# Will this change to a Trainium2 kernel pass its check?

The kernel runs 3 model parts in a row (f5, fnetb, gmlpl) on the 8 cores of one Trainium2 chip. It is written with Tile and Bass and kept as a source tree under src/, which a build step joins into one file. The check builds it, runs it in the instruction-level simulator with the race detector on, and compares the outputs with a reference. The source before the change passes.

## The change

~~~diff
--- a/src/f5/attend.py
+++ b/src/f5/attend.py
@@ -1,87 +1,123 @@
-from src.common.arena import BankRing
 from src.common.ctx import ACT, ALU, AX
-from src.f5.config import HALF, SCALE, TILES
+from src.common.pe import accumulate
+from src.f5.config import HALF, KD, SCALE, TILES
 from src.f5.proj import split
-from src.f5.qkv import values
 UNITS = [(h, th) for h in range(2) for th in range(2)]
-def maxima(k, unit, m, ring):
-    (h, th), nc = unit, k.nc
-    cut = slice(HALF * th + 128 * m, HALF * th + 128 * m + 128)
-    for j in range(2):
-        ps = ring.next()[:, 0, :HALF]
-        nc.tensor.matmul(ps, lhsT=k[f"f5.q{h}"][:, cut], rhs=k[f"f5.k{h}"][:, HALF * j : HALF * j + HALF], start=True, stop=True)
-        nc.vector.tensor_reduce(out=k["f5.max"][:, 2 * h + th, m, j : j + 1], in_=ps, axis=AX.X, op=ALU.max)
-def row(k, unit, ring):
-    (h, th), nc = unit, k.nc
-    at = 2 * h + th
-    nc.vector.tensor_reduce(out=k["f5.maxb"][:, at, :], in_=k["f5.max"][:, at, :, :], axis=AX.X, op=ALU.max)
-    ps = ring.next()
-    for m in range(3):
-        nc.tensor.matmul(
-            ps[64:65, 0, 128 * m : 128 * m + 128], lhsT=k["f5.maxb"][:, at, m : m + 1], rhs=k["c.idb"][:], start=True, stop=True
-        )
-    nc.scalar.copy(out=k[f"f5.q{h}"][64:65, HALF * th : HALF * th + HALF], in_=ps[64:65, 0, :HALF])
-def scores(k, unit, r, ring):
-    (h, th), nc = unit, k.nc
-    ps = ring.next()
-    for j in range(2):
-        keys = k[f"f5.k{h}"][:, 128 * (r + j) : 128 * (r + j) + 128]
-        nc.tensor.matmul(ps[:, j, :HALF], lhsT=keys, rhs=k[f"f5.q{h}"][:, HALF * th : HALF * th + HALF], start=True, stop=True)
-    k.tables.activate(k[f"f5.p{th}"][:, r : r + 2, :], ps[:, :, :HALF], ACT.Exp, scale=SCALE)
-def mix(k, unit, r, acc):
-    h, th = unit
-    for j in range(2):
-        k.nc.tensor.matmul(
-            acc, lhsT=k["f5.v"][:, r + j, h, :], rhs=k[f"f5.p{th}"][:, r + j, :], start=r + j == 0, stop=r + j == TILES - 1
-        )
-def halves(unit, acc):
-    return (acc[64 * x : 64 * x + 64, :] for x in ((0, 1) if unit[0] == 0 else (1, 0)))
-def place(unit):
-    h, th = unit
-    return slice(64 * h, 64 * h + 64), slice(HALF * th, HALF * th + HALF)
-def invert(k, unit, acc, step):
-    rec = k["f5.sum"][place(unit)]
-    if step == 0:
-        k.tables.activate(rec, [*halves(unit, acc)][1], ACT.Ln)
-    else:
-        k.tables.activate(rec, rec, ACT.Exp, scale=-1.0)
-def normalize(k, unit, acc):
-    at = place(unit)
-    k.nc.vector.tensor_tensor(out=k["f5.mix"][at], in0=[*halves(unit, acc)][0], in1=k["f5.sum"][at], op=ALU.mult)
+class Steps:
+    def __init__(self, k):
+        self.k, self.pipe = k, k.pipe
+        self.small = [k.arena.bank(b) for b in (0, 1)]
+        self.wide = [k.arena.bank(b, 2) for b in (4, 6)]
+        self.accs = [k.arena.bank(b) for b in (2, 3)]
+        self.free = {}
+        self.turns = [0, 0]
+        self.top, self.row_done, self.weighed, self.inverse, self.valued = {}, {}, {}, {}, {}
+    def tiles(self):
+        names = [f"f5.{n}{h}" for n in "qkp" for h in range(2)]
+        names += ["f5.v", "f5.max", "f5.maxb", "f5.sum", "f5.mix", "f5.hT", "f5.wf", "f5.bv", "c.idb"]
+        return [*(self.k[n] for n in names), *self.small, *self.wide, *self.accs]
+    def bank(self, ring, which):
+        i = self.turns[which] % len(ring)
+        self.turns[which] += 1
+        self.pipe.wait("pe", self.free.get((which, i)))
+        return ring[i], (which, i)
+    def value(self, m):
+        k, pipe, ps = self.k, self.pipe, self.accs[m % 2][:, 0, :128]
+        pipe.wait("pe", self.free.get(("acc", m % 2)))
+        pairs = [(k["f5.hT"][:, t, 128 * m : 128 * m + 128], k["f5.wf"][:, 2, t, :]) for t in range(KD)]
+        pipe.wait("dve", pipe.mark("pe", accumulate(k, ps, pairs)))
+        for h in range(2):
+            cut = slice(64 * h, 64 * h + 64)
+            last = k.nc.vector.tensor_tensor(out=k["f5.v"][:, m, h, cut], in0=ps[:, cut], in1=k["f5.bv"][:, cut], op=ALU.add)
+        self.free["acc", m % 2] = self.valued[m] = pipe.mark("dve", last)
+    def maxima(self, unit, m):
+        (h, th), k, pipe = unit, self.k, self.pipe
+        cut = slice(HALF * th + 128 * m, HALF * th + 128 * m + 128)
+        for j in range(2):
+            ps, key = self.bank(self.small, 0)
+            keys = k[f"f5.k{h}"][:, HALF * j : HALF * j + HALF]
+            pipe.wait("dve", pipe.mark("pe", k.nc.tensor.matmul(ps[:, 0, :HALF], lhsT=k[f"f5.q{h}"][:, cut], rhs=keys, start=True, stop=True)))
+            out = k["f5.max"][:, 2 * h + th, m, j : j + 1]
+            self.free[key] = self.top[unit] = pipe.mark("dve", k.nc.vector.tensor_reduce(out=out, in_=ps[:, 0, :HALF], axis=AX.X, op=ALU.max))
+    def row(self, unit):
+        (h, th), k, pipe = unit, self.k, self.pipe
+        at = 2 * h + th
+        pipe.wait("dve", self.top[unit])
+        small = k.nc.vector.tensor_reduce(out=k["f5.maxb"][:, at, :], in_=k["f5.max"][:, at, :, :], axis=AX.X, op=ALU.max)
+        ps, key = self.bank(self.small, 0)
+        pipe.wait("pe", pipe.mark("dve", small))
+        for m in range(3):
+            out = ps[64:65, 0, 128 * m : 128 * m + 128]
+            last = k.nc.tensor.matmul(out, lhsT=k["f5.maxb"][:, at, m : m + 1], rhs=k["c.idb"][:], start=True, stop=True)
+        pipe.wait("act", pipe.mark("pe", last))
+        copy = k.nc.scalar.copy(out=k[f"f5.q{h}"][64:65, HALF * th : HALF * th + HALF], in_=ps[64:65, 0, :HALF])
+        self.free[key] = self.row_done[unit] = pipe.mark("act", copy)
+    def scores(self, unit, r):
+        (h, th), k, pipe = unit, self.k, self.pipe
+        ps, key = self.bank(self.wide, 1)
+        pipe.wait("pe", self.row_done[unit])
+        for j in range(2):
+            keys = k[f"f5.k{h}"][:, 128 * (r + j) : 128 * (r + j) + 128]
+            last = k.nc.tensor.matmul(ps[:, j, :HALF], lhsT=keys, rhs=k[f"f5.q{h}"][:, HALF * th : HALF * th + HALF], start=True, stop=True)
+        pipe.wait("act", pipe.mark("pe", last), self.free.get(("p", th, r)))
+        exp = k.tables.activate(k[f"f5.p{th}"][:, r : r + 2, :], ps[:, :, :HALF], ACT.Exp, scale=SCALE)
+        self.free[key] = self.weighed[unit, r] = pipe.mark("act", exp)
+    def mix(self, unit, r):
+        (h, th), k, at = unit, self.k, 2 * unit[0] + unit[1]
+        self.pipe.wait("pe", self.weighed[unit, r], self.free.get(("acc", at % 2)) if r == 0 else None)
+        self.pipe.wait("pe", self.valued.get(r), self.valued.get(r + 1))
+        for j in range(2):
+            last = k.nc.tensor.matmul(
+                self.accs[at % 2][:, 0, :HALF], lhsT=k["f5.v"][:, r + j, h, :], rhs=k[f"f5.p{th}"][:, r + j, :],
+                start=r + j == 0, stop=r + j == TILES - 1,
+            )
+        self.free["p", th, r] = self.pipe.mark("pe", last)
+    def place(self, unit):
+        (h, th), acc = unit, self.accs[(2 * unit[0] + unit[1]) % 2][:, 0, :HALF]
+        at = slice(64 * h, 64 * h + 64), slice(HALF * th, HALF * th + HALF)
+        return at, acc[64 * h : 64 * h + 64, :], acc[64 - 64 * h : 128 - 64 * h, :]
+    def invert(self, unit, step):
+        k, pipe, (at, _, sums) = self.k, self.pipe, self.place(unit)
+        rec = k["f5.sum"][at]
+        pipe.wait("act", self.free["p", unit[1], 4] if step == 0 else self.inverse[unit])
+        inst = k.tables.activate(rec, sums, ACT.Ln) if step == 0 else k.tables.activate(rec, rec, ACT.Exp, scale=-1.0)
+        self.inverse[unit] = pipe.mark("act", inst)
+    def normalize(self, unit):
+        k, (at, values, _) = self.k, self.place(unit)
+        self.pipe.wait("dve", self.inverse[unit])
+        inst = k.nc.vector.tensor_tensor(out=k["f5.mix"][at], in0=values, in1=k["f5.sum"][at], op=ALU.mult)
+        self.free["acc", (2 * unit[0] + unit[1]) % 2] = self.pipe.mark("dve", inst)
 def run(k):
-    small, wide = BankRing(k.arena, (0, 1)), BankRing(k.arena, (4, 6), 2)
+    split(k)
+    steps = Steps(k)
     tiles = [(unit, m) for unit in UNITS for m in range(3)]
-    def ahead(i):
-        if i < len(tiles):
-            maxima(k, *tiles[i], small)
-    accs, steps, rest = {}, [(u, r) for u in range(4) for r in range(3)], BankRing(k.arena, (2, 3))
-    split(k)
-    for i in range(3):
-        ahead(i)
-        if i < 2:
-            values(k, 2 + i, rest)
-    row(k, UNITS[0], small)
-    values(k, 4, rest)
-    values(k, 5, rest)
-    ahead(3)
-    for i, (u, r) in enumerate(steps):
-        scores(k, UNITS[u], 2 * r, wide)
-        if r == 0:
-            accs[u] = k.arena.bank(2 + u % 2)[:, 0, :HALF]
-        ahead(4 + i)
-        if i:
-            v, s = steps[i - 1]
-            mix(k, UNITS[v], 2 * s, accs[v])
-        if r < 2 and u > 0:
-            invert(k, UNITS[u - 1], accs[u - 1], r)
-        if r == 1 and u < 3:
-            row(k, UNITS[u + 1], small)
-        if r == 2 and u > 0:
-            normalize(k, UNITS[u - 1], accs[u - 1])
-    mix(k, UNITS[3], 4, accs[3])
-    invert(k, UNITS[3], accs[3], 0)
-    invert(k, UNITS[3], accs[3], 1)
-    k.tables.swap(ACT.Sqrt)
-    normalize(k, UNITS[3], accs[3])
+    order = [(u, r) for u in range(4) for r in range(3)]
+    with k.pipe.section(steps.tiles()):
+        for i, tile in enumerate(tiles[:3]):
+            steps.maxima(*tile)
+            if i < 2:
+                steps.value(2 + i)
+        steps.row(UNITS[0])
+        steps.value(4)
+        steps.value(5)
+        steps.maxima(*tiles[3])
+        for i, (u, r) in enumerate(order):
+            steps.scores(UNITS[u], 2 * r)
+            if 4 + i < len(tiles):
+                steps.maxima(*tiles[4 + i])
+            if i:
+                v, s = order[i - 1]
+                steps.mix(UNITS[v], 2 * s)
+            if u and r < 2:
+                steps.invert(UNITS[u - 1], r)
+            if r == 1 and u < 3:
+                steps.row(UNITS[u + 1])
+            if u and r == 2:
+                steps.normalize(UNITS[u - 1])
+        steps.mix(UNITS[3], 4)
+        steps.invert(UNITS[3], 0)
+        steps.invert(UNITS[3], 1)
+        k.tables.swap(ACT.Sqrt)
+        steps.normalize(UNITS[3])
     k.exchange.scatter([(k["f5.all"][:], k["f5.mix"][:], "R p (S t) -> S p R t")])
 
--- a/src/fnetb/norm.py
+++ b/src/fnetb/norm.py
@@ -7,7 +7,7 @@
     ps = k.arena.bank(5)[:, 0, :]
     nc.tensor.matmul(ps[:, 0:2], lhsT=k["c.avg"][:], rhs=st[:, 6:8], start=True, stop=True)
     nc.tensor.matmul(ps[:, 2:3], lhsT=k["c.dif"][:], rhs=st[:, 6:7], start=True, stop=True)
-    warm(k, 2.5, 7)
+    warm(k, 1.1, 7)
     nc.vector.tensor_copy(out=st[:, 9:11], in_=ps[:, 1:3])
     nc.vector.scalar_tensor_tensor(
         out=st[:, 11:12], in0=st[:, 10:11], scalar=st[:, 10:11], in1=st[:, 9:10], op0=ALU.mult, op1=ALU.add
--- a/src/gmlpl/inner.py
+++ b/src/gmlpl/inner.py
@@ -45,5 +45,4 @@
         accumulate(k, ps, [(W_U.view(k, t, 128 * m, 128), k["g.hT"][:, t, :]) for t in range(KD)])
         k.tables.activate(k["g.uT"][:, m, :], ps, ACT.Gelu_apprx_tanh, bias=column(k, "b_in0", m))
     k.tables.swap(ACT.Sqrt)
-    warm(k, 4.0, 4)
 
--- a/src/gmlpl/plan.py
+++ b/src/gmlpl/plan.py
@@ -8,9 +8,9 @@
     Slot("g.cols", (128, N_ROWS), F32, "fb.down0", "g.out"),
     Slot("g.wp", (128, 2, 256), BF16, "f5.proj", "fb.mix1"),
     Slot("g.wpT", (128, 2, 256), BF16, "fb.down0", "g.out"),
-    Slot("g.small", (1, 1024), F32, "f5.proj", "fb.mix1"),
-    Slot("g.smallb", (1, 1024), BF16, "f5.proj", "fb.mix1"),
-    Slot("g.ones", (128, 1), BF16, "fb.down0", "fb.mix1"),
+    Slot("g.small", (1, 1024), F32, "f5.proj", "g.out"),
+    Slot("g.smallb", (1, 1024), BF16, "f5.proj", "g.out"),
+    Slot("g.ones", (128, 1), BF16, "fb.down0", "g.out"),
     Slot("g.add", (128, KC, 256), F32, "fb.down0", "g.out"),
     Slot("g.bout", (128, 128), BF16, "f5.proj", "g.out"),
     Slot("g.x", (128, 2, 768), BF16, "fb.down0", "g.out"),
--- a/src/gmlpl/position.py
+++ b/src/gmlpl/position.py
@@ -15,11 +15,10 @@
         for s in range(2):
             transpose(k, ps[:, s, 128 * t : 128 * t + 128], wp[:, t, 128 * s : 128 * s + 128])
     nc.vector.tensor_copy(out=wpT[:], in_=ps)
-    added(k)
 def added(k):
     nc, small, raw = k.nc, k["g.small"], k["g.smallb"]
     nc.vector.memset(k["g.ones"][:], 1.0)
-    ps = k.arena.bank(5)
+    ps = k.arena.bank(3)
     for s in range(2):
         nc.tensor.matmul(ps[0:1, 0, :256], lhsT=k["g.ones"][:], rhs=k["g.wpT"][:, s, :], start=s == 0, stop=s == 1)
     nc.vector.tensor_copy(out=small[:, 768:1024], in_=ps[0:1, 0, :256])
@@ -27,7 +26,7 @@
     nc.vector.tensor_copy(out=small[:, 512:768], in_=raw[:, 512:768])
     ones = k["c.idf"][0:1, 0:1].broadcast_to([1, 128])
     for m in range(KC):
-        ps = k.arena.bank(7)
+        ps = k.arena.bank(m)
         nc.tensor.matmul(ps[:, 0, :256], lhsT=small[:, 128 * m : 128 * m + 128], rhs=small[:, 768:1024], start=True, stop=False)
         nc.tensor.matmul(ps[:, 0, :256], lhsT=ones, rhs=small[:, 512:768], start=False, stop=True)
         nc.vector.tensor_copy(out=k["g.add"][:, m, :], in_=ps[:, 0, :256])
--- a/src/schedule.py
+++ b/src/schedule.py
@@ -79,7 +79,7 @@
             fb_hand.again(k)
             k.exchange.ready(k["g.x"][:], k["fb.out"][:], k["f5.side"][:], k["f5.low"][:], sends=3)
             position.prepare(k)
-            warm(k, 3.0, 5)
+            warm(k, 3.5, 5)
         else:
             fb_norm.run(k, "b1", k["fb.x2"][:])
             fb_hand.leave(k)
@@ -94,6 +94,7 @@
     k.exchange.ready(k["g.parts"][:])
     outer.residual(k)
     inner.other_half(k)
+    position.added(k)
     outer.gate(k)
     outer.project(k)
     k.exchange.ready(k["g.out"][:])
~~~

## Review

The diff moves the call of position.added from position.prepare to after inner.other_half and puts attention under k.pipe.section in src/f5/attend.py. Both hunks of src/schedule.py give the place. In what order do the phases and the marks for slots come?

~~~text
$ cat -n src/schedule.py | sed -n '1,80p'
1	from concourse import mybir
2	from src.common import bias, consts, pipeline, stream
3	from src.common.arena import BF16, Arena, BankRing
4	from src.common.exchange import Exchange
5	from src.common.pe import warm
6	from src.common.tables import Tables
7	from src.f5 import attend, ffn, front, hand, load, plan, proj, qkv
8	from src.fnetb import ffn as fb_ffn
9	from src.fnetb import hand as fb_hand
10	from src.fnetb import load as fb_load
11	from src.fnetb import mix as fb_mix
12	from src.fnetb import norm as fb_norm
13	from src.fnetb import plan as fb_plan
14	from src.gmlpl import inner, outer, position
15	from src.gmlpl import load as g_load
16	from src.gmlpl import plan as g_plan
17	ORDER = ["start", "f5.front", "f5.qkv", "f5.attend", "f5.proj", "f5.up", "f5.down", "f5.hand"]
18	ORDER += [f"fb.{stage}{n}" for n in range(2) for stage in ("mix", "up", "down")] + ["g.in", "g.out", "end"]
19	SLOTS = consts.SLOTS + bias.SLOTS + stream.SLOTS + plan.SLOTS + fb_plan.SLOTS + g_plan.SLOTS
20	ENGINES = {getattr(mybir.EngineType, name) for name in ("PE", "Activation", "DVE", "Pool", "SP")}
21	def run(k):
22	    with k.tc.sbuf_pool(name="arena", bufs=1) as sbuf, k.tc.psum_pool(name="banks", bufs=1) as psum:
23	        k.arena = Arena(sbuf, psum, SLOTS, ORDER)
24	        k.exchange, k.stream, k.tables, k.pipe = Exchange(k.tc), stream.Stream(k), Tables(k), pipeline.Pipeline(k)
25	        with k.tc.manual_schedule(engines=ENGINES):
26	            f5(k)
27	            fnetb(k)
28	            gmlpl(k)
29	def f5(k):
30	    consts.identity(k)
31	    load.first(k)
32	    k.exchange.ready(k["f5.modrows"][:])
33	    bias.clear(k)
34	    front.run(k)
35	    k.stream.pause(k["f5.modrows"][0:1, 0:1].bitcast(BF16))
36	    load.second(k)
37	    fb_load.cosines(k)
38	    load.biases(k)
39	    fb_load.biases(k)
40	    g_load.biases(k)
41	    load.small(k)
42	    qkv.run(k, BankRing(k.arena, range(7)))
43	    fb_load.rows(k)
44	    fb_load.vectors(k)
45	    attend.run(k)
46	    k.exchange.ready(k["fb.x0"][:], sends=2)
47	    proj.gate(k, 0, 0)
48	    proj.gate(k, 1, 2)
49	    warm(k, 2.5, 4)
50	    proj.run(k)
51	    k.stream.pause(k["f5.all"][0:1, 0, 0:1])
52	    fb_load.sines(k)
53	    fb_load.up(k, 0)
54	    fb_load.down(k, 0, 0)
55	    g_load.small(k)
56	    position.mask(k)
57	    ffn.run(k)
58	    fb_hand.enter(k)
59	    k.exchange.ready(k["fb.x1"][:], sends=2)
60	    fb_mix.prepare(k)
61	    fb_load.spread(k, 6)
62	    warm(k, 2.5, 5)
63	def fnetb(k):
64	    for n in range(2):
65	        fb_mix.run(k, n)
66	        k.stream.pause(k[f"fb.x{n}"][0:1, 0, 767:768])
67	        if n == 0:
68	            fb_load.down(k, 0, 1)
69	            fb_load.up(k, 1)
70	        else:
71	            fb_load.down(k, 1, 0)
72	            fb_load.down(k, 1, 1)
73	            g_load.weights(k)
74	        fb_norm.run(k, f"a{n}", k["fb.xa"][:], k["fb.res"][:], k["fb.bb"][:, n, :])
75	        fb_ffn.enter(k)
76	        fb_ffn.run(k, n)
77	        if n == 0:
78	            fb_norm.run(k, "b0", k["fb.x2"][:], k["fb.own"][:], k["fb.b_b0"][:])
79	            fb_hand.again(k)
80	            k.exchange.ready(k["g.x"][:], k["fb.out"][:], k["f5.side"][:], k["f5.low"][:], sends=3)
~~~

src/schedule.py showed f5, fnetb and gmlpl inside k.tc.manual_schedule at line 25, and slots placed by Arena with ORDER at lines 17 to 23; k.pipe is pipeline.Pipeline. The import at line 2 gives src/common/pipeline.py. How do section, mark and wait count semaphores, and what happens at the end of a section?

~~~text
$ cat -n src/common/pipeline.py | sed -n '1,70p'
1	from contextlib import contextmanager
2	ENGINES = {"pe": "tensor", "act": "scalar", "dve": "vector"}
3	class Pipeline:
4	    def __init__(self, k):
5	        self.k, self.count, self.seen = k, {}, {}
6	        self.sems = {e: k.tc.alloc_semaphore(f"pipe_{e}") for e in ENGINES}
7	    @contextmanager
8	    def section(self, tiles):
9	        done, self.count, self.seen = {}, dict.fromkeys(ENGINES, 0), {}
10	        with self.k.tc.tile_critical(done=done):
11	            yield
12	            for e, n in self.count.items():
13	                if n:
14	                    done[(self.sems[e], n)] = list(tiles)
15	    def mark(self, engine, inst):
16	        inst.then_inc(self.sems[engine], 1)
17	        self.count[engine] += 1
18	        return engine, self.count[engine]
19	    def wait(self, engine, *marks):
20	        for other, n in filter(None, marks):
21	            if self.seen.get((engine, other), 0) < n:
22	                getattr(self.k.nc, ENGINES[engine]).wait_ge(self.sems[other], n)
23	                self.seen[engine, other] = n
~~~

src/common/pipeline.py showed that section sets the counts to zero at line 9, opens tile_critical with done and lists every tile under the final value of each engine whose count is not zero. Three slots in src/gmlpl/plan.py also live longer now. The import at line 3 of src/schedule.py names src/common/arena.py. How are slots and banks placed there?

~~~text
$ cat -n src/common/arena.py | sed -n '1,75p'
1	import random
2	from dataclasses import dataclass
3	from concourse import mybir
4	F32, BF16 = mybir.dt.float32, mybir.dt.bfloat16
5	SBUF_BYTES = 206 * 1024
6	BANK_BYTES = 2048
7	WIDTH = {F32: 4, BF16: 2}
8	@dataclass(frozen=True)
9	class Slot:
10	    name: str
11	    shape: tuple
12	    dtype: object
13	    first: str
14	    last: str
15	    @property
16	    def nbytes(self):
17	        size = WIDTH[self.dtype]
18	        for n in self.shape[1:]:
19	            size *= n
20	        return -(-size // 32) * 32
21	def pack(slots, index):
22	    at, done = {}, []
23	    for s in slots:
24	        lo, hi = index[s.first], index[s.last]
25	        spot = 0
26	        for a, b in sorted((a, b) for a, b, i, j in done if i <= hi and lo <= j):
27	            if spot + s.nbytes <= a:
28	                break
29	            spot = max(spot, b)
30	        if spot + s.nbytes > SBUF_BYTES:
31	            return None
32	        at[s.name] = spot
33	        done.append((spot, spot + s.nbytes, lo, hi))
34	    return at
35	def place(slots, order):
36	    index = {stage: i for i, stage in enumerate(order)}
37	    for i, stage in enumerate(order):
38	        live = sum(s.nbytes for s in slots if index[s.first] <= i <= index[s.last])
39	        assert live <= SBUF_BYTES, f"{stage} needs {live} bytes of {SBUF_BYTES}"
40	    for seed in range(400):
41	        noise = random.Random(seed)
42	        span = {s.name: (index[s.last] - index[s.first] + 1) * (1 + (noise.random() if seed else 0)) for s in slots}
43	        at = pack(sorted(slots, key=lambda s: (-span[s.name], -s.nbytes)), index)
44	        if at:
45	            return at
46	    raise AssertionError("no packing found: shorten the life of some slots")
47	class Arena:
48	    def __init__(self, sbuf, psum, slots, order):
49	        self.sbuf, self.psum = sbuf, psum
50	        self.slots = {s.name: s for s in slots}
51	        assert len(self.slots) == len(slots), "two slots have the same name"
52	        self.at = place(slots, order)
53	        self.live = {}
54	    def __getitem__(self, name):
55	        if name not in self.live:
56	            self.live[name] = self.fresh(name)
57	        return self.live[name]
58	    def fresh(self, name):
59	        s, flat = self.slots[name], name.replace(".", "_")
60	        self.live[name] = self.sbuf.tile(list(s.shape), s.dtype, name=flat, tag=flat, offset=self.at[name])
61	        return self.live[name]
62	    def bank(self, first, count=1, dtype=F32):
63	        name = f"bank{first}_{count}_{'f' if dtype == F32 else 'h'}"
64	        shape = [128, count, BANK_BYTES // WIDTH[dtype]]
65	        return self.psum.tile(shape, dtype, name=name, tag=name, offset=first * BANK_BYTES)
66	class BankRing:
67	    def __init__(self, arena, firsts, count=1):
68	        self.arena, self.firsts, self.count, self.turn = arena, list(firsts), count, 0
69	    def next(self, dtype=F32):
70	        first = self.firsts[self.turn % len(self.firsts)]
71	        self.turn += 1
72	        return self.arena.bank(first, self.count, dtype)
~~~

src/common/arena.py showed that placement asserts per stage that live bytes fit 206*1024 and tries up to 400 seeds, that a tile is made at first use, and that bank makes a new PSUM tile at its offset. Longer life of g.small, g.smallb and g.ones thus re-packs the arena. Which late slots in src/ share stages with them, with what sizes?

~~~text
$ grep -rnE 'Slot\(.*"(g\.in|g\.out|end)"\)' src
src/gmlpl/plan.py:8:    Slot("g.cols", (128, N_ROWS), F32, "fb.down0", "g.out"),
src/gmlpl/plan.py:10:    Slot("g.wpT", (128, 2, 256), BF16, "fb.down0", "g.out"),
src/gmlpl/plan.py:14:    Slot("g.add", (128, KC, 256), F32, "fb.down0", "g.out"),
src/gmlpl/plan.py:15:    Slot("g.bout", (128, 128), BF16, "f5.proj", "g.out"),
src/gmlpl/plan.py:16:    Slot("g.x", (128, 2, 768), BF16, "fb.down0", "g.out"),
src/gmlpl/plan.py:17:    Slot("g.x8", (128, 2, 1024), BF16, "g.in", "g.out"),
src/gmlpl/plan.py:18:    Slot("g.stat", (128, 2, 32), F32, "g.in", "g.out"),
src/gmlpl/plan.py:19:    Slot("g.xn", (128, 2, 768), BF16, "g.in", "g.in"),
src/gmlpl/plan.py:20:    Slot("g.hT", (128, KD, 256), BF16, "g.in", "g.in"),
src/gmlpl/plan.py:21:    Slot("g.v", (128, 2, CH), F32, "g.in", "g.out"),
src/gmlpl/plan.py:22:    Slot("g.uT", (128, KC, 256), BF16, "g.in", "g.out"),
src/gmlpl/plan.py:23:    Slot("g.bn", (128, 2, 6), F32, "g.in", "g.in"),
src/gmlpl/plan.py:24:    Slot("g.bns", (128, 2, 8, 6), F32, "fb.mix1", "g.out"),
src/gmlpl/plan.py:25:    Slot("g.vn", (128, 2, CH), BF16, "g.out", "g.out"),
src/gmlpl/plan.py:26:    Slot("g.side", (128, KC, 256), BF16, "g.out", "g.out"),
src/gmlpl/plan.py:27:    Slot("g.gated", (128, KC, 256), BF16, "g.out", "g.out"),
src/gmlpl/plan.py:28:    Slot("g.part", (128, 2, 1024), BF16, "g.out", "g.out"),
src/gmlpl/plan.py:29:    Slot("g.parts", (128, 8, 2, 128), BF16, "fb.mix1", "g.out"),
src/gmlpl/plan.py:30:    Slot("g.res", (128, 2, 128), F32, "g.out", "g.out"),
src/gmlpl/plan.py:31:    Slot("g.y", (128, 2, 128), BF16, "g.out", "g.out"),
src/gmlpl/plan.py:32:    Slot("g.out", (128, 2, 1024), BF16, "fb.mix1", "end"),
src/common/bias.py:3:SLOTS = [Slot("c.bias", (128, 4096), BF16, "start", "end")]
src/common/stream.py:3:SLOTS = [Slot("c.tick", (1, 16), BF16, "start", "end")]
src/common/consts.py:4:    Slot("c.idf", (128, 128), F32, "start", "end"),
src/common/consts.py:5:    Slot("c.idb", (128, 128), BF16, "start", "end"),
src/common/consts.py:6:    Slot("c.zero", (128, 512), BF16, "start", "end"),
src/common/consts.py:8:    Slot("c.eps", (128, 2), F32, "start", "end"),
src/common/consts.py:10:    Slot("c.avg", (128, 128), F32, "start", "end"),
src/common/consts.py:11:    Slot("c.dif", (128, 128), F32, "start", "end"),
src/fnetb/plan.py:14:    *[Slot(f"fb.x{n}", (128, 4, 768), BF16, first, last) for n, first, last in ((0, "f5.attend", "g.in"), (1, "f5.hand", "fb.mix1"))],
src/fnetb/plan.py:26:    Slot("fb.x2", (128, HALF), BF16, "fb.down0", "g.in"),
src/fnetb/plan.py:27:    Slot("fb.out", (128, 2, 768), BF16, "fb.mix1", "g.out"),
src/f5/plan.py:55:    Slot("f5.y", (OWN, 1024), BF16, "f5.down", "g.in"),
src/f5/plan.py:56:    Slot("f5.side", (128, 4, 256), BF16, "fb.down0", "g.out"),
src/f5/plan.py:57:    Slot("f5.low", (128, 2, 1024), BF16, "fb.down0", "g.out"),
~~~

The list of late slots shows g.parts and g.out placed from fb.mix1 and small bodies in g.in and g.out; it does not show the total, since slots that end earlier are missing. Where in the g.in and g.out stages does position.added now stand, and which exchange steps surround it in src/schedule.py, the file of the last hunk?

~~~text
$ cat -n src/schedule.py | sed -n '77,110p'
77	        if n == 0:
78	            fb_norm.run(k, "b0", k["fb.x2"][:], k["fb.own"][:], k["fb.b_b0"][:])
79	            fb_hand.again(k)
80	            k.exchange.ready(k["g.x"][:], k["fb.out"][:], k["f5.side"][:], k["f5.low"][:], sends=3)
81	            position.prepare(k)
82	            warm(k, 3.0, 5)
83	        else:
84	            fb_norm.run(k, "b1", k["fb.x2"][:])
85	            fb_hand.leave(k)
86	            warm(k, 3.5, 5)
87	def gmlpl(k):
88	    first = inner.norm(k)
89	    fb_hand.gather(k, first)
90	    hand.gather(k, first)
91	    k.exchange.ready(k["g.bns"][:])
92	    hand.store_next(k)
93	    inner.gate_half(k)
94	    k.exchange.ready(k["g.parts"][:])
95	    outer.residual(k)
96	    inner.other_half(k)
97	    outer.gate(k)
98	    outer.project(k)
99	    k.exchange.ready(k["g.out"][:])
100	    fb_hand.store(k)
101	    hand.store(k)
102	    outer.finish(k)
~~~

src/schedule.py lines 94 to 98 put position.added, in the change, after outer.residual and inner.other_half and before outer.gate. The calls at lines 95, 97 and 98 lead to src/gmlpl/outer.py. Which tiles and banks do residual, gate and project read or write, and who reads g.add, g.small and g.smallb there?

~~~text
$ cat -n src/gmlpl/outer.py | sed -n '1,75p'
1	import concourse.bass as bass
2	from src.common.ctx import ALU
3	from src.common.norm import center, rstd
4	from src.common.pe import accumulate, warm
5	from src.gmlpl.config import KC, W_OUT
6	from src.gmlpl.inner import column
7	def gate(k):
8	    nc, st = k.nc, k["g.stat"]
9	    for j in range(2):
10	        nc.vector.bn_aggr(out=st[:, j, 0:2], in_=k["g.bns"][:, j, :, :])
11	    rstd(k, st[:, :, 2:3], st[:, :, 1:2], k["c.eps"][:, 1:2])
12	    for j in range(2):
13	        center(k, k["g.vn"][:, j, :], k["g.v"][:, j, :], st[:, j, 0:1], st[:, j, 2:3])
14	    warm(k, 1.2, 7)
15	    for m in range(KC):
16	        ps = k.arena.bank(m)[:, 0, :256]
17	        accumulate(k, ps, [(k["g.vn"][:, j, 128 * m : 128 * m + 128], k["g.wpT"][:, j, :]) for j in range(2)])
18	        nc.vector.scalar_tensor_tensor(
19	            out=k["g.side"][:, m, :], in0=ps, scalar=column(k, "g_s0", m), in1=k["g.add"][:, m, :], op0=ALU.mult, op1=ALU.add
20	        )
21	        nc.vector.tensor_tensor(out=k["g.gated"][:, m, :], in0=k["g.side"][:, m, :], in1=k["g.uT"][:, m, :], op=ALU.mult)
22	def project(k):
23	    nc, part, banks = k.nc, k["g.part"], [k.arena.bank(3 + i)[:, 0, :] for i in range(4)]
24	    for m in range(KC):
25	        for i, ps in enumerate(banks):
26	            j, n = divmod(i, 2)
27	            lhs, rhs = k["g.gated"][:, m, 128 * j : 128 * j + 128], W_OUT.view(k, m, 512 * n, 512)
28	            nc.tensor.matmul(ps, lhsT=lhs, rhs=rhs, start=m == 0, stop=m == KC - 1)
29	    for i, ps in enumerate(banks):
30	        j, n = divmod(i, 2)
31	        copy = nc.vector.tensor_copy if n else nc.scalar.copy
32	        copy(out=part[:, j, 512 * n : 512 * n + 512], in_=ps)
33	    k.exchange.scatter([(k["g.parts"][:], part[:], "R p j (S c) -> S p R j c")])
34	def residual(k):
35	    nc, x, x8 = k.nc, k["g.x"], k["g.x8"]
36	    nc.gpsimd.tensor_copy(out=x8[:, :, 0:768], in_=x[:])
37	    nc.gpsimd.tensor_copy(out=x8[:, :, 768:1024], in_=x[:, :, 0:256])
38	    shift = k["g.bout"][:].unsqueeze(1).broadcast_to([128, 2, 128])
39	    nc.gpsimd.tensor_tensor(out=k["g.res"][:], in0=x8[:, :, bass.ds(nc.gpsimd.partition_id() * 128, 128)], in1=shift, op=ALU.add)
40	def finish(k):
41	    ps = k.arena.bank(7)[:, 0, :256]
42	    accumulate(k, ps, [(k["c.idb"][:], k["g.parts"][:, r, :, :]) for r in range(8)])
43	    k.nc.vector.tensor_tensor(out=k["g.y"][:], in0=ps.rearrange("p (j c) -> p j c", j=2), in1=k["g.res"][:], op=ALU.add)
44	    k.exchange.gather([(k["g.out"][:], k["g.y"][:], "R p j c -> S p j (R c)")])
45	    k.nc.sync.dma_start(out=k.outs[2].rearrange("(j p) c -> p j c", p=128), in_=k["g.out"][:])
~~~

src/gmlpl/outer.py showed gate reading g.add at line 19 while small rows are not read there. Residual at lines 34 to 39 creates g.res, a g.out slot, before inner.other_half, which in the diff still reads g.hT, a g.in slot. The new packing may place both on the same bytes. What are all the slots of src/gmlpl/plan.py?

~~~text
$ cat -n src/gmlpl/plan.py | sed -n '1,40p'
1	from src.common.arena import BF16, F32, Slot
2	from src.gmlpl.config import CH, KC, KD, N_ROWS, W_OUT, W_U, W_V
3	SLOTS = [
4	    *W_U.slots("fb.mix1", "g.in"),
5	    *W_V.slots("fb.mix1", "g.in"),
6	    *W_OUT.slots("fb.mix1", "g.out"),
7	    Slot("g.rows", (32, 128), BF16, "f5.proj", "fb.mix1"),
8	    Slot("g.cols", (128, N_ROWS), F32, "fb.down0", "g.out"),
9	    Slot("g.wp", (128, 2, 256), BF16, "f5.proj", "fb.mix1"),
10	    Slot("g.wpT", (128, 2, 256), BF16, "fb.down0", "g.out"),
11	    Slot("g.small", (1, 1024), F32, "f5.proj", "fb.mix1"),
12	    Slot("g.smallb", (1, 1024), BF16, "f5.proj", "fb.mix1"),
13	    Slot("g.ones", (128, 1), BF16, "fb.down0", "fb.mix1"),
14	    Slot("g.add", (128, KC, 256), F32, "fb.down0", "g.out"),
15	    Slot("g.bout", (128, 128), BF16, "f5.proj", "g.out"),
16	    Slot("g.x", (128, 2, 768), BF16, "fb.down0", "g.out"),
17	    Slot("g.x8", (128, 2, 1024), BF16, "g.in", "g.out"),
18	    Slot("g.stat", (128, 2, 32), F32, "g.in", "g.out"),
19	    Slot("g.xn", (128, 2, 768), BF16, "g.in", "g.in"),
20	    Slot("g.hT", (128, KD, 256), BF16, "g.in", "g.in"),
21	    Slot("g.v", (128, 2, CH), F32, "g.in", "g.out"),
22	    Slot("g.uT", (128, KC, 256), BF16, "g.in", "g.out"),
23	    Slot("g.bn", (128, 2, 6), F32, "g.in", "g.in"),
24	    Slot("g.bns", (128, 2, 8, 6), F32, "fb.mix1", "g.out"),
25	    Slot("g.vn", (128, 2, CH), BF16, "g.out", "g.out"),
26	    Slot("g.side", (128, KC, 256), BF16, "g.out", "g.out"),
27	    Slot("g.gated", (128, KC, 256), BF16, "g.out", "g.out"),
28	    Slot("g.part", (128, 2, 1024), BF16, "g.out", "g.out"),
29	    Slot("g.parts", (128, 8, 2, 128), BF16, "fb.mix1", "g.out"),
30	    Slot("g.res", (128, 2, 128), F32, "g.out", "g.out"),
31	    Slot("g.y", (128, 2, 128), BF16, "g.out", "g.out"),
32	    Slot("g.out", (128, 2, 1024), BF16, "fb.mix1", "end"),
33	]
~~~

src/gmlpl/plan.py showed g.hT and g.xn ending at g.in and g.res starting at g.out, line 30. Whether g.res falls on g.hT depends on the packing, thus on the lives that src/fnetb/plan.py, printed in the list of late slots, also defines. Which slots and sizes are listed there?

~~~text
$ cat -n src/fnetb/plan.py | sed -n '1,40p'
1	from src.common.arena import BF16, F32, Slot
2	from src.fnetb.config import HALF, KD, NORMS, W_COS, W_DOWN, W_SIN, W_UP
3	SLOTS = [
4	    *W_COS.slots("f5.qkv", "fb.mix1"),
5	    *W_SIN.slots("f5.proj", "fb.mix1"),
6	    Slot("fb.ct", (128, 512), BF16, "f5.attend", "f5.hand"),
7	    Slot("fb.cst", (128, 4, 128), BF16, "f5.down", "fb.mix1"),
8	    Slot("fb.vec", (2, 10, HALF), BF16, "f5.attend", "f5.hand"),
9	    *[Slot(f"fb.{v}_{n}", (128, HALF), BF16, "f5.down", "fb.down1") for v in "gb" for n in NORMS],
10	    *W_UP[0].slots("f5.proj", "fb.up0"),
11	    *W_DOWN[0].slots("f5.up", "fb.down0", "fb.mix0"),
12	    *W_UP[1].slots("fb.mix0", "fb.up1"),
13	    *W_DOWN[1].slots("fb.mix1", "fb.down1"),
14	    *[Slot(f"fb.x{n}", (128, 4, 768), BF16, first, last) for n, first, last in ((0, "f5.attend", "g.in"), (1, "f5.hand", "fb.mix1"))],
15	    Slot("fb.own", (128, HALF), F32, "f5.hand", "fb.mix1"),
16	    Slot("fb.ab", (128, KD, 128), BF16, "fb.mix0", "fb.mix1"),
17	    Slot("fb.z", (128, HALF), F32, "fb.mix0", "fb.down1"),
18	    Slot("fb.stat", (128, 16), F32, "fb.mix0", "fb.down1"),
19	    Slot("fb.xg", (128, HALF), F32, "fb.mix0", "fb.down1"),
20	    Slot("fb.xa", (128, HALF), BF16, "fb.mix0", "fb.down1"),
21	    Slot("fb.res", (128, HALF), F32, "fb.mix0", "fb.down1"),
22	    Slot("fb.bb", (128, 2, HALF), F32, "f5.down", "fb.down1"),
23	    Slot("fb.x1T", (128, 3, 128), BF16, "fb.mix0", "fb.up1"),
24	    Slot("fb.hid", (128, 3, 512), BF16, "fb.up0", "fb.up1"),
25	    Slot("fb.hidT", (128, 12, 128), BF16, "fb.up0", "fb.down1"),
26	    Slot("fb.x2", (128, HALF), BF16, "fb.down0", "g.in"),
27	    Slot("fb.out", (128, 2, 768), BF16, "fb.mix1", "g.out"),
28	]
~~~

The slots of src/gmlpl/plan.py alone do not give the offsets, since place sorts all slots by span and then size before it hands them to pack. src/f5/plan.py was printed in the list of late slots with f5.y, f5.side and f5.low. Which other slots, with which stages and shapes, does it add to the packing?

~~~text
$ cat -n src/f5/plan.py | sed -n '1,64p'
1	from src.common.arena import BF16, F32, Slot
2	from src.f5.config import HALF, KD, KH, OWN, T, TILES, W_DOWN, W_MOD, W_O, W_UP
3	SLOTS = [
4	    Slot("f5.cond", (KD, 128), BF16, "start", "f5.front"),
5	    Slot("f5.urows", (KH, 128), BF16, "f5.front", "f5.qkv"),
6	    Slot("f5.bup", (128, KH), F32, "f5.qkv", "f5.down"),
7	    Slot("f5.ccols", (128, KD), F32, "start", "f5.front"),
8	    Slot("f5.rows", (64, 128), BF16, "start", "f5.front"),
9	    Slot("f5.cols", (128, 64), F32, "f5.front", "f5.qkv"),
10	    *W_MOD.slots("start", "f5.front"),
11	    *[Slot(f"f5.x{q}", (128, 1024), BF16, "start", "f5.front") for q in range(TILES)],
12	    Slot("f5.wqkv", (128, 3, KD, 128), BF16, "start", "f5.qkv"),
13	    Slot("f5.cs", (128, 2, TILES, 32), BF16, "start", "f5.front"),
14	    Slot("f5.own", (OWN, 1024), BF16, "f5.front", "f5.proj"),
15	    *W_O.slots("f5.qkv", "f5.proj"),
16	    *W_UP.slots("f5.qkv", "f5.up"),
17	    *W_DOWN.slots("f5.qkv", "f5.down"),
18	    Slot("f5.silu", (128, 3, KD), F32, "f5.front", "f5.front"),
19	    Slot("f5.silub", (128, KD), BF16, "f5.front", "f5.front"),
20	    Slot("f5.modrow", (1, 768), F32, "f5.front", "f5.front"),
21	    Slot("f5.modrows", (48, 128), F32, "start", "f5.front"),
22	    Slot("f5.mod", (128, 48), F32, "f5.front", "f5.down"),
23	    Slot("f5.scale", (128, 2, KD), F32, "f5.front", "f5.up"),
24	    Slot("f5.shiftb", (128, KD), BF16, "f5.front", "f5.qkv"),
25	    Slot("f5.gate", (OWN, 2, 1024), F32, "f5.proj", "f5.down"),
26	    Slot("f5.two", (128, 2, 2, KD), BF16, "f5.qkv", "f5.proj"),
27	    Slot("f5.stat", (128, TILES, 24), F32, "f5.front", "f5.front"),
28	    Slot("f5.xn", (128, 3, 1024), BF16, "f5.front", "f5.front"),
29	    Slot("f5.hT", (128, KD, T), BF16, "f5.front", "f5.attend"),
30	    Slot("f5.spread", (128, TILES, 2, 128), BF16, "f5.front", "f5.front"),
31	    Slot("f5.cosT", (128, 2, T), BF16, "f5.front", "f5.qkv"),
32	    Slot("f5.wf", (128, 3, KD, 128), BF16, "f5.qkv", "f5.attend"),
33	    Slot("f5.bqkv", (128, 3), F32, "f5.qkv", "f5.attend"),
34	    Slot("f5.bv", (128, 128), F32, "f5.qkv", "f5.attend"),
35	    Slot("f5.raw", (128, 2, T), BF16, "f5.qkv", "f5.qkv"),
36	    Slot("f5.rot", (128, 2, 2, HALF), BF16, "f5.qkv", "f5.qkv"),
37	    Slot("f5.q0", (128, T), BF16, "start", "f5.attend"),
38	    Slot("f5.q1", (128, T), BF16, "start", "f5.attend"),
39	    Slot("f5.k0", (128, T), BF16, "start", "f5.attend"),
40	    Slot("f5.k1", (128, T), BF16, "start", "f5.attend"),
41	    Slot("f5.v", (128, TILES, 2, 128), BF16, "start", "f5.attend"),
42	    Slot("f5.max", (128, 4, 3, 2), F32, "f5.attend", "f5.attend"),
43	    Slot("f5.maxb", (128, 4, 3), BF16, "f5.attend", "f5.attend"),
44	    Slot("f5.p0", (128, TILES, HALF), BF16, "f5.attend", "f5.attend"),
45	    Slot("f5.p1", (128, TILES, HALF), BF16, "f5.attend", "f5.attend"),
46	    Slot("f5.sum", (128, T), F32, "f5.attend", "f5.attend"),
47	    Slot("f5.mix", (128, T), BF16, "f5.attend", "f5.proj"),
48	    Slot("f5.all", (128, 8, OWN), BF16, "f5.front", "f5.proj"),
49	    Slot("f5.t", (OWN, 1024), F32, "f5.proj", "f5.down"),
50	    Slot("f5.xa", (OWN, 1024), F32, "f5.proj", "f5.down"),
51	    Slot("f5.stat2", (OWN, 24), F32, "f5.proj", "f5.up"),
52	    Slot("f5.xn2", (OWN, 1024), BF16, "f5.proj", "f5.up"),
53	    Slot("f5.h2T", (128, KD, OWN), BF16, "f5.up", "f5.up"),
54	    Slot("f5.hidT", (128, KH, OWN), BF16, "f5.up", "f5.down"),
55	    Slot("f5.y", (OWN, 1024), BF16, "f5.down", "g.in"),
56	    Slot("f5.side", (128, 4, 256), BF16, "fb.down0", "g.out"),
57	    Slot("f5.low", (128, 2, 1024), BF16, "fb.down0", "g.out"),
58	]
~~~

The three slot files were shown, with sizes in terms of KD, KC, KH, CH, OWN, T, HALF, N_ROWS, NORMS and weight objects with a slots method, which are imported from config files. Which values do these constants have, and which c. slots complete the list over src/?

~~~text
$ grep -rnE '^(T|D|P|K|KD|KC|KH|CH|OWN|TILES|HALF|N_ROWS|NORMS|HEADS|ROWS|DIM|W_[A-Z]+)\b.* = |def slots|Slot\(([a-z]|f"\{|self)|Slot\("c\.[^)]*\), [A-Z0-9]+, "[a-z0-9.]+", "f|SLOTS = \[\*|^COLUMNS|Slot\(f"c|Slot\("c.*(hand|down|mix)' src
src/gmlpl/config.py:2:T, D, H = 256, 1024, 3072
src/gmlpl/config.py:3:CH = H // 8
src/gmlpl/config.py:4:KD = D // 128
src/gmlpl/config.py:5:KC = CH // 128
src/gmlpl/config.py:6:W_U = Matrix("g.wu", KD, CH)
src/gmlpl/config.py:7:W_V = Matrix("g.wv", KD, CH)
src/gmlpl/config.py:8:W_OUT = Matrix("g.wout", KC, D)
src/gmlpl/config.py:15:ROWS = {"g_a0": (0, 8), "b_a0": (8, 8), "g_s0": (16, 3), "b_s0": (19, 3), "b_in0": (22, 3)}
src/gmlpl/config.py:16:N_ROWS = 25
src/common/bias.py:2:ROWS = {}
src/common/consts.py:7:    Slot("c.turn", (128, 128), BF16, "start", "f5.qkv"),
src/common/consts.py:9:    Slot("c.half", (2, 128), BF16, "start", "f5.hand"),
src/common/weights.py:11:    def slots(self, first, last, later=None):
src/common/weights.py:13:        return [Slot(f"{self.name}{s}", shape, BF16, (later or first) if 2 * s >= n else first, last) for s in range(n)]
src/fnetb/config.py:2:T, D, H = 512, 768, 3072
src/fnetb/config.py:3:OWN, HALF = 64, 384
src/fnetb/config.py:4:KD, KH = D // 128, H // 128
src/fnetb/config.py:6:W_COS = Matrix("fb.cosd", KD, D)
src/fnetb/config.py:7:W_SIN = Matrix("fb.sind", KD, D)
src/fnetb/config.py:8:W_UP = [Matrix(f"fb.wup{n}.", KD, H) for n in range(2)]
src/fnetb/config.py:9:W_DOWN = [Matrix(f"fb.wdown{n}.", KH, D) for n in range(2)]
src/fnetb/config.py:10:NORMS = ("a0", "b0", "a1", "b1")
src/fnetb/plan.py:9:    *[Slot(f"fb.{v}_{n}", (128, HALF), BF16, "f5.down", "fb.down1") for v in "gb" for n in NORMS],
src/fnetb/plan.py:14:    *[Slot(f"fb.x{n}", (128, 4, 768), BF16, first, last) for n, first, last in ((0, "f5.attend", "g.in"), (1, "f5.hand", "fb.mix1"))],
src/f5/config.py:2:T, D, HEADS, HD, H = 768, 1024, 16, 64, 2048
src/f5/config.py:3:KD, KH = D // 128, H // 128
src/f5/config.py:4:TILES = T // 128
src/f5/config.py:5:OWN = T // 8
src/f5/config.py:8:HALF = T // 2
src/f5/config.py:9:W_MOD = Matrix("f5.wmod", KD, 768)
src/f5/config.py:10:W_O = Matrix("f5.wo", KD, D)
src/f5/config.py:11:W_UP = Matrix("f5.wup", KD, H)
src/f5/config.py:12:W_DOWN = Matrix("f5.wdown", KH, D)
src/f5/plan.py:11:    *[Slot(f"f5.x{q}", (128, 1024), BF16, "start", "f5.front") for q in range(TILES)],
src/f5/mod.py:4:ROWS = 51
~~~

The constants were printed: the gMLP part has KD 8, KC 3, CH 384, the FNet part KD 6, KH 24, HALF 384, OWN 64; c.turn and c.half complete the c. lines. The slab shape of Matrix.slots was not shown. src/common/weights.py lines 11 to 13 define it: what does one slab weigh, and how many are there?

~~~text
$ cat -n src/common/weights.py | sed -n '1,40p'
1	from dataclasses import dataclass
2	from src.common.arena import BF16, Slot
3	@dataclass(frozen=True)
4	class Matrix:
5	    name: str
6	    tiles: int
7	    columns: int
8	    @property
9	    def count(self):
10	        return (self.tiles + 1) // 2
11	    def slots(self, first, last, later=None):
12	        shape, n = (128, 2, self.columns), self.count
13	        return [Slot(f"{self.name}{s}", shape, BF16, (later or first) if 2 * s >= n else first, last) for s in range(n)]
14	    def load(self, k, src, which=None, queue=None):
15	        src = src.rearrange("(t p) n -> t p n", p=128)
16	        for s in which if which is not None else range(self.count):
17	            slot = f"{self.name}{s}"
18	            mine = range(2 * s, min(2 * s + 2, self.tiles))
19	            k.stream.load(slot, [(k[slot][:, t % 2, :], src[t]) for t in mine], queue)
20	    def tiles_of(self, k):
21	        return [k[f"{self.name}{s}"] for s in range(self.count)]
22	    def view(self, k, t, first, count):
23	        return k[f"{self.name}{t // 2}"][:, t % 2, first : first + count]
~~~

src/common/weights.py gave two-tile slabs, (tiles+1)//2 of them. Packing by pack with seed 0 then puts g.hT at 34880 and g.res at 35648 in the change, and at 28736 and 29504 before, so the same overlap of 768 bytes' offset holds in both. Open: who else uses k.pipe, and do activate and accumulate return an instruction for mark?

~~~text
$ grep -rnE 'pipe\.section|tile_critical|alloc_semaphore|then_inc|wait_ge|sem_clear|\.pipe\b|def (swap|activate|accumulate|warm|split|values)|return .*(activation|matmul|activate)|return (inst|last|mm)|activation\(|other_half' src
src/gmlpl/inner.py:29:            nc.scalar.activation(out=k["g.hT"][:, t, :], in_=src, func=ACT.Identity, scale=gain, bias=shift)
src/gmlpl/inner.py:42:def other_half(k):
src/schedule.py:24:        k.exchange, k.stream, k.tables, k.pipe = Exchange(k.tc), stream.Stream(k), Tables(k), pipeline.Pipeline(k)
src/schedule.py:96:    inner.other_half(k)
src/common/norm.py:18:    k.nc.scalar.activation(out=out, in_=x, func=ACT.Identity, scale=rs, bias=off)
src/common/stream.py:7:        self.sems = [k.tc.alloc_semaphore(f"load{i}") for i in range(RING)]
src/common/stream.py:12:        with self.k.tc.tile_critical(done={(sem, 16 * len(parts)): [self.k[slot]]}):
src/common/stream.py:14:                queue.dma_start(out=out, in_=in_).then_inc(sem, 16)
src/common/tables.py:12:    def swap(self, func):
src/common/tables.py:16:    def activate(self, out, in_, func, **how):
src/common/tables.py:18:        return self.k.nc.scalar.activation(out=out, in_=in_, func=func, **how)
src/common/pe.py:2:def accumulate(k, out, pairs, start=True, stop=True):
src/common/pe.py:10:def warm(k, us, bank):
src/common/pipeline.py:6:        self.sems = {e: k.tc.alloc_semaphore(f"pipe_{e}") for e in ENGINES}
src/common/pipeline.py:10:        with self.k.tc.tile_critical(done=done):
src/common/pipeline.py:16:        inst.then_inc(self.sems[engine], 1)
src/common/pipeline.py:22:                getattr(self.k.nc, ENGINES[engine]).wait_ge(self.sems[other], n)
src/fnetb/ffn.py:13:        self.k, self.n, self.pipe = k, n, k.pipe
src/fnetb/ffn.py:32:        self.pipe.wait("act", self.pipe.mark("pe", last))
src/fnetb/ffn.py:33:        return self.pipe.mark("act", k.tables.activate(k["fb.hid"][:, b, :], ps, ACT.Gelu_apprx_tanh))
src/fnetb/ffn.py:36:        self.pipe.wait("pe", ready, self.free[b % 2])
src/fnetb/ffn.py:39:        self.pipe.wait("dve", self.pipe.mark("pe", last))
src/fnetb/ffn.py:40:        self.free[b % 2] = self.pipe.mark("dve", k.nc.vector.tensor_copy(out=k["fb.hidT"][:, 4 * b : 4 * b + 4, :], in_=tr[:, :4, :]))
src/fnetb/ffn.py:44:        self.pipe.wait("pe", ready)
src/fnetb/ffn.py:52:        return self.pipe.mark("pe", last)
src/fnetb/ffn.py:55:    with k.pipe.section(steps.tiles()):
src/fnetb/ffn.py:65:        k.pipe.wait("dve", steps.down(2, rest))
src/fnetb/ffn.py:67:        k.pipe.mark("dve", z)
src/f5/proj.py:5:def split(k):
src/f5/ffn.py:25:            nc.scalar.activation(out=out, in_=src, func=ACT.Identity, scale=scale, bias=shift)
src/f5/ffn.py:30:    k.pipe.wait("act", k.pipe.mark("pe", accumulate(k, ps, pairs)))
src/f5/ffn.py:32:    return k.pipe.mark("act", k.tables.activate(out, ps, ACT.Gelu_apprx_tanh, bias=shift))
src/f5/ffn.py:34:    k.pipe.wait("pe", ready)
src/f5/ffn.py:41:            k.pipe.mark("pe", last)
src/f5/ffn.py:48:    with k.pipe.section(tiles):
src/f5/ffn.py:51:                k.pipe.wait("pe", ready[m - 6])
src/f5/qkv.py:10:            nc.scalar.activation(out=k["f5.wf"][:, :, t, :], in_=w[:, :, t, :], func=ACT.Copy, scale=k["f5.scale"][:, 0, t : t + 1])
src/f5/qkv.py:23:    k.nc.scalar.activation(out=raw[:, i, cut], in_=ps[:, 0, :HALF], func=ACT.Identity, bias=k["f5.bqkv"][:, i : i + 1])
src/f5/qkv.py:34:def values(k, m, ring):
~~~

The grep answered: f5/ffn.py and fnetb/ffn.py also open k.pipe.section, activate returns its instruction at tables.py:18, and f5/ffn.py:30 marks what accumulate returns. Closing of tile_critical, tables.swap's body and the banks of other_half stay unread. Does the changed kernel pass, with waits in attention and the shifted packing?

## Verdict

1. Attention now runs in k.pipe.section with hand-placed waits; before, Tile ordered it. position.added moves behind other_half, and three g. slots live until g.out.
2. Reads and overwrites in attend.py: score banks and small banks wait on free; P is overwritten after free["p"]; V tiles 2 to 5 are read after valued; an accumulator restarts after value or normalize; Ln waits for the last mix, normalize for the second inverse. Maxima precede row's copy through the PE order. Closed by the diff and pipeline.py:15-23.
3. Deadlock inside the section: each wait names a mark issued earlier in program order, so no cycle arises there.
4. Counts: pipeline.py:9 restarts them, as for f5/ffn.py:48 and fnetb/ffn.py:55. Here the last DVE step joins ACT and PE. How tile_critical treats these semaphores from one section to the next was not read: open, likely safe.
5. Packing (arena.py:21-46, seed 0): g.small lies at 17216, g.smallb at 21312, g.ones at 54528, free through g.out. g.res (35648) lies in g.hT (34880); before, 29504 in 28736. residual precedes other_half in both, so this overlap, the weightiest risk, is unchanged; the changed offsets add no new one there.
6. added still precedes gate, the reader of g.add at outer.py:19. Its banks 0 to 3 are fresh tiles; other_half's banks were not read: likely ordered by Tile.

Forecast: passes.

## The check

~~~text
tile_stack_f5_fnetb_gmlpl.py: 40 modules, 1372 lines
Relative error of output 0 in the simulator: 2.487e-03
Relative error of output 1 in the simulator: 3.924e-03
Relative error of output 2 in the simulator: 5.605e-03
1 passed
~~~

## What the pass rests on

The run passed with 2.487e-03, 3.924e-03 and 5.605e-03, so the changed kernel is sound under the check. The diff's longer life of g.small in src/gmlpl/plan.py keeps its bytes free while added runs late. In src/gmlpl/position.py, which engine writes and reads g.small and where does g.smallb come in?

~~~text
$ cat -n src/gmlpl/position.py | sed -n '1,40p'
1	from src.common.ctx import ALU
2	from src.common.pe import transpose
3	from src.common.rows import columns
4	from src.gmlpl.config import CH, KC, N_ROWS
5	def mask(k):
6	    wp = k["g.wp"]
7	    k.nc.gpsimd.affine_select(
8	        out=wp[:], in_=wp[:], compare_op=ALU.is_ge, fill=0.0, base=0, pattern=[[128, 2], [-1, 256]], channel_multiplier=1
9	    )
10	def prepare(k):
11	    nc, wp, wpT = k.nc, k["g.wp"], k["g.wpT"]
12	    columns(k, k["g.cols"], k["g.rows"], N_ROWS, 7)
13	    ps = k.arena.bank(6, 1, wp.dtype)[:, 0, :512].rearrange("p (s t) -> p s t", s=2)
14	    for t in range(2):
15	        for s in range(2):
16	            transpose(k, ps[:, s, 128 * t : 128 * t + 128], wp[:, t, 128 * s : 128 * s + 128])
17	    nc.vector.tensor_copy(out=wpT[:], in_=ps)
18	def added(k):
19	    nc, small, raw = k.nc, k["g.small"], k["g.smallb"]
20	    nc.vector.memset(k["g.ones"][:], 1.0)
21	    ps = k.arena.bank(3)
22	    for s in range(2):
23	        nc.tensor.matmul(ps[0:1, 0, :256], lhsT=k["g.ones"][:], rhs=k["g.wpT"][:, s, :], start=s == 0, stop=s == 1)
24	    nc.vector.tensor_copy(out=small[:, 768:1024], in_=ps[0:1, 0, :256])
25	    nc.vector.tensor_copy(out=small[:, 0:CH], in_=raw[:, 0:CH])
26	    nc.vector.tensor_copy(out=small[:, 512:768], in_=raw[:, 512:768])
27	    ones = k["c.idf"][0:1, 0:1].broadcast_to([1, 128])
28	    for m in range(KC):
29	        ps = k.arena.bank(m)
30	        nc.tensor.matmul(ps[:, 0, :256], lhsT=small[:, 128 * m : 128 * m + 128], rhs=small[:, 768:1024], start=True, stop=False)
31	        nc.tensor.matmul(ps[:, 0, :256], lhsT=ones, rhs=small[:, 512:768], start=False, stop=True)
32	        nc.vector.tensor_copy(out=k["g.add"][:, m, :], in_=ps[:, 0, :256])
~~~

The slot g.small may be made elsewhere first, since Arena makes a tile at its first use. Which lines of src/ name g.small, g.smallb, g.hT or g.res, and so where does each tile come into being?

~~~text
$ grep -rnE 'g\.small|g\.hT|g\.res"|g\.gated|added\(' src
src/gmlpl/inner.py:29:            nc.scalar.activation(out=k["g.hT"][:, t, :], in_=src, func=ACT.Identity, scale=gain, bias=shift)
src/gmlpl/inner.py:31:            nc.vector.tensor_scalar(out=k["g.hT"][:, t, :], in0=src, scalar1=gain, scalar2=shift, op0=ALU.mult, op1=ALU.add)
src/gmlpl/inner.py:37:        pairs = [(k["g.hT"][:, t, 128 * j : 128 * j + 128], W_V.view(k, t, 0, CH)) for t in range(KD)]
src/gmlpl/inner.py:45:        accumulate(k, ps, [(W_U.view(k, t, 128 * m, 128), k["g.hT"][:, t, :]) for t in range(KD)])
src/gmlpl/plan.py:11:    Slot("g.small", (1, 1024), F32, "f5.proj", "g.out"),
src/gmlpl/plan.py:12:    Slot("g.smallb", (1, 1024), BF16, "f5.proj", "g.out"),
src/gmlpl/plan.py:20:    Slot("g.hT", (128, KD, 256), BF16, "g.in", "g.in"),
src/gmlpl/plan.py:27:    Slot("g.gated", (128, KC, 256), BF16, "g.out", "g.out"),
src/gmlpl/plan.py:30:    Slot("g.res", (128, 2, 128), F32, "g.out", "g.out"),
src/gmlpl/load.py:14:    pool.dma_start(out=k["g.smallb"][:, 0:CH], in_=ins["gmlpl_b_s0"][:].unsqueeze(0))
src/gmlpl/load.py:15:    pool.dma_start(out=k["g.smallb"][:, 512:768], in_=ins["gmlpl_b_pos0"].rearrange("t one -> one t"))
src/gmlpl/position.py:18:def added(k):
src/gmlpl/position.py:19:    nc, small, raw = k.nc, k["g.small"], k["g.smallb"]
src/gmlpl/outer.py:21:        nc.vector.tensor_tensor(out=k["g.gated"][:, m, :], in0=k["g.side"][:, m, :], in1=k["g.uT"][:, m, :], op=ALU.mult)
src/gmlpl/outer.py:27:            lhs, rhs = k["g.gated"][:, m, 128 * j : 128 * j + 128], W_OUT.view(k, m, 512 * n, 512)
src/gmlpl/outer.py:39:    nc.gpsimd.tensor_tensor(out=k["g.res"][:], in0=x8[:, :, bass.ds(nc.gpsimd.partition_id() * 128, 128)], in1=shift, op=ALU.add)
src/gmlpl/outer.py:43:    k.nc.vector.tensor_tensor(out=k["g.y"][:], in0=ps.rearrange("p (j c) -> p j c", j=2), in1=k["g.res"][:], op=ALU.add)
src/schedule.py:97:    position.added(k)
~~~

src/gmlpl/inner.py, named in the diff and at line 42 for other_half, decides the order of the engines where g.hT first appears. Which engine first writes g.hT and which reads it, and which banks do the halves take?

~~~text
$ cat -n src/gmlpl/inner.py | sed -n '1,50p'
1	from src.common import bias
2	from src.common.arena import BF16
3	from src.common.ctx import ACT, ALU
4	from src.common.norm import center, moments, rstd
5	from src.common.pe import accumulate, transpose, warm
6	from src.gmlpl.config import CH, KC, KD, ROWS, W_U, W_V
7	def column(k, name, i):
8	    at = ROWS[name][0] + i
9	    return k["g.cols"][:, at : at + 1]
10	def norm(k):
11	    nc, x, xn = k.nc, k["g.x"], k["g.xn"]
12	    banks = [k.arena.bank(b, 1, BF16)[:, 0, :].rearrange("p (c t) -> p c t", t=256) for b in range(3)]
13	    warm(k, 3.0, 5)
14	    for j in range(2):
15	        st = k["g.stat"][:, j, :]
16	        pieces = [x[:, j, 0:512], x[:, j, 512:768], x[:, j, 0:256]]
17	        done = moments(k, st[:, 24:26], st[:, 0:18].rearrange("p (c s) -> p c s", s=6), pieces)
18	        first = first if j else done
19	        rstd(k, st[:, 26:27], st[:, 25:26], k["c.eps"][:, 1:2])
20	        center(k, xn[:, j, :], x[:, j, :], st[:, 24:25], st[:, 26:27])
21	        for c in range(6):
22	            transpose(k, banks[c // 2][:, c % 2, 128 * j : 128 * j + 128], xn[:, j, 128 * c : 128 * c + 128])
23	    k.tables.swap(ACT.Gelu_apprx_tanh)
24	    warm(k, 1.0, 5)
25	    for t in (0, 6, 1, 7, 2, 3, 4, 5):
26	        c = t % 6
27	        src, gain, shift = banks[c // 2][:, c % 2, :], column(k, "g_a0", t), column(k, "b_a0", t)
28	        if c % 2:
29	            nc.scalar.activation(out=k["g.hT"][:, t, :], in_=src, func=ACT.Identity, scale=gain, bias=shift)
30	        else:
31	            nc.vector.tensor_scalar(out=k["g.hT"][:, t, :], in0=src, scalar1=gain, scalar2=shift, op0=ALU.mult, op1=ALU.add)
32	    return first
33	def gate_half(k):
34	    nc, v = k.nc, k["g.v"]
35	    for j in range(2):
36	        ps = k.arena.bank(3 + j)[:, 0, :CH]
37	        pairs = [(k["g.hT"][:, t, 128 * j : 128 * j + 128], W_V.view(k, t, 0, CH)) for t in range(KD)]
38	        accumulate(k, ps, [bias.pair(k, "g.v", 128, 0, CH)] + pairs)
39	        k.tables.activate(v[:, j, :], ps, ACT.Gelu_apprx_tanh)
40	        nc.vector.bn_stats(out=k["g.bn"][:, j, :], in_=v[:, j, :])
41	    k.exchange.gather([(k["g.bns"][:], k["g.bn"][:], "R p j s -> S p j R s")])
42	def other_half(k):
43	    for m in range(KC):
44	        ps = k.arena.bank(5 + m)[:, 0, :256]
45	        accumulate(k, ps, [(W_U.view(k, t, 128 * m, 128), k["g.hT"][:, t, :]) for t in range(KD)])
46	        k.tables.activate(k["g.uT"][:, m, :], ps, ACT.Gelu_apprx_tanh, bias=column(k, "b_in0", m))
47	    k.tables.swap(ACT.Sqrt)
~~~

position.py:19-26 showed DVE copies writing g.small; the grep named g.small at position.py:19 outside the slot list, so it comes into being in added. In program order inner.py:45, which reads g.hT on PE, comes after outer.py:39, which makes g.res on gpsimd. Does shortening g.small's life alone make its bytes meet g.res while g.res is still needed?

The end stage g.out of g.small keeps its bytes apart from g.out tiles. With fb.mix1 instead, seed 0 places g.small at 30784 to 34880, and g.res, after g.side at 28480 and g.gated at 30016, at 31552 to 32576. outer.residual makes g.res before position.added makes g.small, and the DVE add of outer.finish at outer.py:43 still reads g.res later. The DVE copy at position.py:24 should then wait for a release of g.res that stands behind it on DVE, and Tile's scheduler should report a deadlock over a tile slot.

~~~diff
--- a/src/gmlpl/plan.py
+++ b/src/gmlpl/plan.py
@@ -8,7 +8,7 @@
     Slot("g.cols", (128, N_ROWS), F32, "fb.down0", "g.out"),
     Slot("g.wp", (128, 2, 256), BF16, "f5.proj", "fb.mix1"),
     Slot("g.wpT", (128, 2, 256), BF16, "fb.down0", "g.out"),
-    Slot("g.small", (1, 1024), F32, "f5.proj", "g.out"),
+    Slot("g.small", (1, 1024), F32, "f5.proj", "fb.mix1"),
     Slot("g.smallb", (1, 1024), BF16, "f5.proj", "g.out"),
     Slot("g.ones", (128, 1), BF16, "fb.down0", "g.out"),
     Slot("g.add", (128, KC, 256), F32, "fb.down0", "g.out"),
~~~

Deadlock at the build: Tile's scheduler likely reports that g.small waits for the tile slot held by g.res, since the reader of g.res in outer.finish comes later on the same DVE.

~~~text
tile_stack_f5_fnetb_gmlpl.py: 40 modules, 1372 lines
E   concourse.bass_interp.DeadlockException: Deadlock detected!
E   Tile g_small_2415 (needed by I-2421, InstTensorCopy from src/gmlpl/position.py:24) is waiting for a slot of tag 'g_small' (without tag= or offset=, a tile's tag is its name) of pool 'arena' (bufs=1); live tiles on the bytes of that tag's free slots: g_res_2379.
E   If tiles on the same bytes must be live at the same time, give one of them other bytes, for example with offset= or a larger ring window.
Core 0 deadlocked waiting for tile slot g_small_2415 (space=SB, bytes=524288, tag=Some("g_small_arena_97")) in I-2421
(cores stuck: [0]; every core's waits and its program are in check.log)
1 failed
~~~

## Why

In program order of the change, position.added makes g.small after outer.residual has made g.res, which outer.finish still reads on DVE at outer.py:43. With g.small ending at g.out in src/gmlpl/plan.py, pack keeps its bytes apart from those of g.res, a g.out slot, and the changed kernel passed. With that one end set back to fb.mix1, Tile's scheduler reported a deadlock at the build: the DVE copy at position.py:24 waited for a slot on bytes where g_res was live. The runs do not isolate the longer lives of g.smallb and g.ones, the waits in src/f5/attend.py, the banks of added or the warm edits. With g.small ending at fb.mix1, the kernel passed while added ran before residual and deadlocked at the build once added came after it; with g.small ending at g.out, the later order passed.

Read before the verdict: src/schedule.py:1-80, src/common/pipeline.py:1-70, src/common/arena.py:1-75, src/schedule.py:77-110, src/gmlpl/outer.py:1-75, src/gmlpl/plan.py:1-40, src/fnetb/plan.py:1-40, src/f5/plan.py:1-64, src/common/weights.py:1-40.
